# Will this change to a Trainium2 kernel pass its check?

The kernel runs 3 model parts in a row (loftr, citri, dsdec) on the 8 cores of one Trainium2 chip. It is written with Tile and Bass and kept as a source tree under src/, which a build step joins into one file. The check builds it, runs it in the instruction-level simulator with the race detector on, and compares the outputs with a reference. The source before the change passes.

## The change

~~~diff
--- a/src/common/exchange.py
+++ b/src/common/exchange.py
@@ -51,4 +51,19 @@
     store = k.nc.sync.dma_start(out=out[:, :], in_=every[:, :], cond=k.nc.sync.partition_id() == 0, max_dma_last_dim=512)
     order = mybir.DependencyInfo(mybir.DependencyClass.NoSync, mybir.DependencyReason.DATA)
     k.tc.add_manual_dep(store.ins, behind.name, order, reason="behind the loads")
+def debug(k, dbg, loc):
+    pool = k.nc.gpsimd
+    for arm in pool.switch_core_id(n=CHIP_ARMS):
+        rank = arm.logical % 8
+        if rank:
+            t = target(arm, 0)
+            n = bin(t["dma_engine_mask"]).count("1")
+            pool.remote_sem_update(remote_sem=dbg[rank], local_sem=loc, **t)
+            pool.wait_ge(loc, n)
+            for j in range(1, 8):
+                pool.nop().then_inc(dbg[j], engines(BY_CORE[j]))
+def debug_wait(k, dbg, engine):
+    for j in range(1, 8):
+        engine.wait_ge(dbg[j], engines(BY_CORE[j]))
+        engine.nop()
 
--- a/src/schedule.py
+++ b/src/schedule.py
@@ -118,10 +118,21 @@
 def run(k):
     n = first(k)
     state.gather(k)
+    k.tc.no_sync_barrier()
+    dbg = [[k.tc.alloc_semaphore(f"dbg{e}_{j}", fresh=True) for j in range(8)] for e in range(2)]
+    loc = [k.tc.alloc_semaphore(f"dloc{e}") for e in range(2)]
+    with k.tc.tile_critical(name="dbg", done={(k.mark[7], 1): [k.a.vr3[:]]}):
+        exchange.debug(k, dbg[0], loc[0])
+        k.nc.gpsimd.keepalive_nop([k.nc.gpsimd.lower_ap(k.a.vr3[:])])
+        k.nc.gpsimd.nop().then_inc(k.mark[7], 1)
+        exchange.debug_wait(k, dbg[0], k.nc.scalar)
+    k.tc.no_sync_barrier()
     n = second(k, n)
     gate.gather(k)
     k.tc.no_sync_barrier()
     with k.tc.tile_critical(name="rows", done={(k.mark[10], 1): [k.y0[:, :], k.a.y0r[:]]}):
+        exchange.debug(k, dbg[1], loc[1])
+        exchange.debug_wait(k, dbg[1], k.nc.scalar)
         out.send(k, k.y0[:, :], (), k.far[0], k.sent[0], k.own[0])
         k.nc.gpsimd.nop().then_inc(k.mark[10], 1)
     n = third(k, n)
~~~

## Review

The diff adds debug and debug_wait to src/common/exchange.py, using target, engines, BY_CORE and CHIP_ARMS. This look reads that file: how do the existing functions send remote increments, on which semaphores, and what does target return for an arm and a core?

~~~text
$ cat -n src/common/exchange.py | sed -n '1,60p'
1	from concourse import mybir
2	from concourse.libnrt import ArmIdentity
3	from concourse.replica_groups import get_dma_mask_from_physical
4	CHIP_ARMS = 128
5	EVERY = [list(range(8))]
6	def broadcast(tc, *moves):
7	    with tc.collective(replica_groups=EVERY, shared_outs=[dst for dst, _, _ in moves], sems=len(moves)) as cc:
8	        incs = [cc.remote_dma_broadcast_einops(dst, src, remote_sem=recv, **pattern) for (dst, src, pattern), recv in zip(moves, cc.sems)]
9	        for (dst, _, _), recv, inc in zip(moves, cc.sems, incs):
10	            cc.wait_inc(recv, inc, acquire=[dst])
11	GATHER = dict(repeat="R p f -> S p R f")
12	ARMS = 128
13	EVERY = [list(range(8))]
14	def broadcast(tc, *moves):
15	    with tc.collective(replica_groups=EVERY, shared_outs=[dst for dst, _, _ in moves], sems=len(moves)) as cc:
16	        incs = [cc.remote_dma_broadcast_einops(dst, src, remote_sem=recv, **pattern) for (dst, src, pattern), recv in zip(moves, cc.sems)]
17	        for (dst, _, _), recv, inc in zip(moves, cc.sems, incs):
18	            cc.wait_inc(recv, inc, acquire=[dst])
19	GATHER = dict(repeat="R p f -> S p R f")
20	def target(arm, rank, arms):
21	    pa = arms[arm.logical - arm.logical % 8 + rank]
22	    return dict(pid=pa.pnc, routing_id=pa.rid, dma_engine_mask=get_dma_mask_from_physical(arm.pa.phys, pa.phys))
23	ARMS = [ArmIdentity(k, n=CHIP_ARMS) for k in range(CHIP_ARMS)]
24	BY_CORE = {arm.logical: arm for arm in ARMS}
25	def target(arm, rank):
26	    pa = BY_CORE[arm.logical - arm.logical % 8 + rank].pa
27	    return dict(pid=pa.pnc, routing_id=pa.rid, dma_engine_mask=get_dma_mask_from_physical(arm.pa.phys, pa.phys))
28	def engines(arm):
29	    return bin(target(arm, 0)["dma_engine_mask"]).count("1")
30	def arrivals(count):
31	    (total,) = {sum(engines(BY_CORE[c + r]) for r in range(1, 8)) for c in range(0, CHIP_ARMS, 8)}
32	    return total * count
33	def to_rank0(k, places, ready, far, sent):
34	    pool = k.nc.gpsimd
35	    for arm in pool.switch_core_id(n=CHIP_ARMS):
36	        rank = arm.logical % 8
37	        if rank:
38	            for sem, value in ready:
39	                pool.wait_ge(sem, value)
40	            for dst, src in places[rank]:
41	                pool.remote_dma(dst, src, remote_sem=far, local_sem=sent, **target(arm, 0))
42	            pool.wait_ge(sent, engines(arm) * len(places[rank]))
43	            pool.nop().then_inc(far, arrivals(len(places[rank])))
44	def landed(k, every, far, count, own, mark):
45	    sp = k.nc.sync
46	    sp.clobber_nop([sp.lower_ap(every[:, :])])
47	    for sem, value in ((far, arrivals(count)), own):
48	        sp.wait_ge(sem, value)
49	    sp.nop().then_inc(mark, 1)
50	def store(k, every, out, behind):
51	    store = k.nc.sync.dma_start(out=out[:, :], in_=every[:, :], cond=k.nc.sync.partition_id() == 0, max_dma_last_dim=512)
52	    order = mybir.DependencyInfo(mybir.DependencyClass.NoSync, mybir.DependencyReason.DATA)
53	    k.tc.add_manual_dep(store.ins, behind.name, order, reason="behind the loads")
~~~

Lines 25-49 show that to_rank0 pairs a remote DMA with local_sem sent and a local increment of far on ranks 1-7, while landed waits far on the sync engine. The diff's other hunk is in run of src/schedule.py. This look asks what surrounds that hunk: where are k.mark, k.far, k.sent, k.own and a.vr3 set or used there?

~~~text
$ cat -n src/schedule.py | sed -n '70,149p'
70	        close(k, n, k.fin[1])
71	    return n
72	def third(k, n):
73	    a = k.a
74	    with section(k, 2, "01234567", "ident ones5 eps e2r sq sqb vc2 gl wex x3f x3 yT y0o y1T y1r x3q xg vc3 r3 r3c ones10 wq3 wkv qn qr turn wukT lat rot latT rotT "
75	                 "wgate wupg", (2, 1, a.kvs[:]), (3, 2, a.qs[:])):
76	        n = e = gate.excite(k, n)
77	        consts.warm(k, 0, 16)
78	        n = gate.forward(k, n)
79	        n = query3.norm(k, n)
80	        n = load3.pads(k, n)
81	        stream.run(k, load3.LAT[4], load3.fourth(k, (k.pe, e.pe)))
82	        n = q = query3.project(k, n, k.mark[2])
83	        n = query3.absorb(k, n, k.mark[3])
84	        n = o = out2.own(k, n)
85	        n = cache.latents(k, n, 3, ((2, 3, 4), (5, 6, 0)), ((k.act, q.act), (k.dve, q.dve), (k.mark[2], 1), (k.mark[3], 2)))
86	        n = cache.rotary(k, n, (7, 3, 5))
87	        n = out2.turn(k, n, o.dve)
88	        close(k, n, k.fin[2])
89	    return n
90	def fourth(k, n):
91	    with section(k, 3, "01234567", "ident eps qall qpad kvall latn lsq gc krt turn latT rotT lat0 P smx PT lat ctxT wuv wupg wdown3 fall y1r",
92	                 (4, 1, k.a.mixs[:]), (8, 1, k.y0[:, :]), rows=k.y1):
93	        n = final.blank(k, n)
94	        n = p = attend.pack(k, n)
95	        stream.run(k, load3.WUP, load3.fifth(k, (k.dve, p.dve)))
96	        out2.send(k, k.y1[:, :], (), k.far[1], k.sent[1], k.own[1])
97	        exchange.landed(k, k.y0, k.far[0], 3, (k.own[0], 48), k.mark[8])
98	        k.nc.tensor.wait_ge(k.act, p.act)
99	        k.nc.tensor.wait_ge(k.dve, p.dve)
100	        n = a = attend.scores(k, n, 0, 1)
101	        n = b = attend.scores(k, n, 1, 1)
102	        n = latent.run(k, n, k.small[10])
103	        k.nc.tensor.wait_ge(k.dve, n.dve)
104	        n = c = attend.scores(k, n, 0, 0)
105	        n = d = attend.scores(k, n, 1, 0)
106	        shifted = []
107	        for t, counts in enumerate(((a.pe, c.pe), (b.pe, d.pe))):
108	            n = softmax.shift(k, n, attend.spans(k, t), k.a.smx[:, t, :], SCALE, counts)
109	            shifted.append(n.dve)
110	        for t in range(2):
111	            n = w = attend.weights(k, n, t, shifted[t])
112	            n = e = softmax.divide(k, n, k.a.P[:, t, :], k.a.smx[:, t, :], w.act)
113	            n = attend.turn(k, n, t, e.dve)
114	        n = attend.context(k, n, k.small[10])
115	        n = attend.mix(k, n, k.mark[4])
116	        close(k, n, k.fin[3])
117	    return n
118	def run(k):
119	    n = first(k)
120	    state.gather(k)
121	    n = second(k, n)
122	    gate.gather(k)
123	    k.tc.no_sync_barrier()
124	    with k.tc.tile_critical(name="rows", done={(k.mark[10], 1): [k.y0[:, :], k.a.y0r[:]]}):
125	        out.send(k, k.y0[:, :], (), k.far[0], k.sent[0], k.own[0])
126	        k.nc.gpsimd.nop().then_inc(k.mark[10], 1)
127	    n = third(k, n)
128	    query3.scatter(k)
129	    n = fourth(k, n)
130	    ffn3.gather_mix(k)
131	    with section(k, 4, "4", "wo3 mixall", (5, 1, k.a.os[:]), (9, 1, k.y1[:, :])) as here:
132	        n = ffn3.oproj(k, n, k.mark[5])
133	        exchange.landed(k, k.y1, k.far[1], 2, (k.own[1], 32), k.mark[9])
134	        close(k, n, k.fin[4])
135	    exchange.store(k, k.y0, k.outs[0], here)
136	    exchange.store(k, k.y1, k.outs[1], here)
137	    ffn3.gather_o(k)
138	    with section(k, 5, "235", "oall x3 xn xnq vc3 xg2 ones11 eps r4 wgate wupg gt ut tt", (6, 1, k.a.hid3[:])):
139	        n = ffn3.norm(k, n)
140	        n = ffn3.gate(k, n, k.mark[6])
141	        close(k, n, k.fin[5])
142	    ffn3.gather_hidden(k)
143	    with section(k, 6, "014", "hidall wdown3 fall fs xn y2T y2r ident"):
144	        n = d = ffn3.down(k, n)
145	        final.send(k, d)
146	        n = final.total(k, n)
147	        close(k, n, k.fin[6])
148	    k.nc.sync.dma_start(out=k.outs[2][:, :], in_=k.a.y2r[:])
~~~

Lines 70-148 show mark[10] incremented inside the rows critical and marks 2-6, 8 and 9 passed onward, but no use of mark[7] or vr3. From the diff's done={(k.mark[7], 1): vr3}, this look asks which lines of src/ use mark[7], vr3, or allocate the marks and other semaphores.

~~~text
$ grep -rnE 'mark\[7\]|vr3|alloc_semaphore|mark\b.*range|\.mark *=|fresh' src
src/schedule.py:18:                 "vr2 vr2b vc2 gl vr3 gc csb", (0, 4, k.a.ssend[:])):
src/schedule.py:43:                 "wdown wsq wex y0c y0o y0r vr3 vc3 csb cs turn ub mu2 c2 c2q rs3 h3 gb2 hid2 yT ysum ysb wq3 wkv wuk wukT lat latT qs qpad lat0 PT wuv wo3",
src/common/arena.py:17:    ("vr3", [32, 128], BF), ("vc3", [128, 32], F32), ("turn", [64, 64], BF), ("gc", [6, 512], BF), ("cs", [64, 2], F32), ("csb", [64, 2], BF),
src/common/kernel.py:11:        self.pe, self.act, self.dve, self.pool = (tc.alloc_semaphore(f"at_{n}") for n in Counts._fields)
src/common/kernel.py:12:        self.ring = [tc.alloc_semaphore(f"ring{i}") for i in range(RING)]
src/common/kernel.py:13:        self.small = [tc.alloc_semaphore(f"small{i}") for i in range(12)]
src/common/kernel.py:14:        self.fin = [tc.alloc_semaphore(f"fin{i}") for i in range(9)]
src/common/kernel.py:15:        self.far = [tc.alloc_semaphore(f"far{i}", fresh=True) for i in range(3)]
src/common/kernel.py:16:        self.sent = [tc.alloc_semaphore(f"sent{i}") for i in range(3)]
src/common/kernel.py:17:        self.own = [tc.alloc_semaphore(f"own{i}") for i in range(2)]
src/common/kernel.py:20:        self.mark = [tc.alloc_semaphore(f"mark{i}") for i in range(11)]
src/dsdec/load.py:6:    consts.rows(sp, k.small[3], a.vr3, [ins["dsdec_g_a"], ins["dsdec_g_m"]])
src/dsdec/load.py:13:    return consts.turn(k, n, k.a.vr3, 32, 7, k.a.vc3[:])
~~~

The grep answers: no line of src/ has mark[7], kernel.py:20 allocates eleven marks, far is fresh but sent is not, and vr3 is listed at schedule.py:18 and 43 and loaded by dsdec/load.py:6. This look, following schedule.py:18 and 43, asks how section names and releases vr3 around the inserted critical.

~~~text
$ cat -n src/schedule.py | sed -n '1,71p'
1	from src.citri import conv, ffn, gate
2	from src.citri import load as load2
3	from src.citri import norm as norm2
4	from src.citri import out as out2
5	from src.common import consts, exchange, softmax, stream
6	from src.common.kernel import CLOSERS, START, close
7	from src.dsdec import attend, cache, final, latent
8	from src.dsdec import ffn as ffn3
9	from src.dsdec import load as load3
10	from src.dsdec import query as query3
11	from src.dsdec.config import SCALE
12	from src.loftr import kv, load, mlp, norm, oproj, out, query, state
13	def section(k, i, banks, names, *ready, rows=None):
14	    done = {(k.fin[i], CLOSERS): k.a.pick(names, banks) + ([rows[:, :]] if rows else [])} | {(k.mark[m], value): [tensor] for m, value, tensor in ready}
15	    return k.tc.tile_critical(name=f"section{i}", done=done)
16	def first(k):
17	    with section(k, 0, "01234567", "ident ones5 ones10 ones11 e0 eps edge x vr1 vr1b brow vc1 xh st1 mv1 rs1 hT neg ek kk vv qT sn sd wk wv wq wo wmup wmdown "
18	                 "vr2 vr2b vc2 gl vr3 gc csb", (0, 4, k.a.ssend[:])):
19	        load.start(k)
20	        n = consts.fixed(k, START)
21	        k.nc.tensor.wait_ge(k.dve, 1)
22	        consts.warm(k, 3, 60)
23	        n = h = norm.first(k, n)
24	        n = p = kv.project(k, n, 0, h)
25	        n = h = norm.second(k, n)
26	        n = kv.counts(k, n)
27	        n = kv.activate(k, n, 0, p.pe)
28	        n = p = kv.project(k, n, 1, h)
29	        n = kv.activate(k, n, 1, p.pe)
30	        n = kv.state(k, n, k.mark[0])
31	        n = query.project(k, n)
32	        n = load2.taps(k, n)
33	        n = load2.columns(k, n)
34	        n = load.columns(k, n)
35	        n = consts.means(k, n)
36	        n = state.blank(k, n)
37	        consts.warm(k, 3, 24)
38	        close(k, n, k.fin[0])
39	    return n
40	def second(k, n):
41	    a = k.a
42	    with section(k, 1, "01234567", "ident e0 ones5 ones10 eps edge sall sn sd qT neg mixT x brow wo x1b mu1 c1 c1q rs2 h2 gb1 vc1 vc2 diag wmup hid1 wmdown wup "
43	                 "wdown wsq wex y0c y0o y0r vr3 vc3 csb cs turn ub mu2 c2 c2q rs3 h3 gb2 hid2 yT ysum ysb wq3 wkv wuk wukT lat latT qs qpad lat0 PT wuv wo3",
44	                 (1, 3, a.e2s[:])):
45	        n = load3.columns(k, n)
46	        n = mlp.bias(k, n)
47	        n = norm2.bias(k, n)
48	        n = conv.diagonals(k, n, range(8))
49	        n = t = state.total(k, n)
50	        n = q = query.mix(k, n)
51	        n = o = oproj.run(k, n)
52	        n = mlp.norm(k, n)
53	        n = u = mlp.up(k, n)
54	        n = load3.turn(k, n)
55	        n = mlp.down(k, n)
56	        stream.run(k, load2.WUP, load2.second(k, t.pe, (q.pe, o.pe, u.pe, n.pe)))
57	        n = conv.edges(k, n)
58	        n = c = conv.run(k, n)
59	        n = r = out.turn(k, n)
60	        n = load3.blank(k, n)
61	        n = norm2.run(k, n, c.pe)
62	        n = u = ffn.up(k, n)
63	        stream.run(k, load3.WQ, load3.third(k, u.pe))
64	        n = out.copy(k, n, r.pe)
65	        n = ffn.down(k, n)
66	        n = gate.squeeze(k, n, k.mark[1])
67	        n = cache.keys(k, n)
68	        n = cache.latents(k, n, 0, ((3, 5, 7), (4, 6, 1)), ((k.act, n.act), (k.dve, n.dve)))
69	        consts.warm(k, 0, 20)
70	        close(k, n, k.fin[1])
71	    return n
~~~

Lines 13-15 make section list vr3 as done on fin[i] at CLOSERS, for section 0 and section 1, with the inserted critical between. The undecided point is the increment a remote update makes. This look asks where lib defines remote_sem_update, keepalive_nop, alloc_semaphore, the fresh flag and no_sync_barrier.

~~~text
$ grep -rnE 'remote_sem_update|def keepalive_nop|def clobber_nop|def alloc_semaphore|fresh\b|def no_sync_barrier|def switch_core_id|def tile_critical' lib/concourse
(library or docs, not printed)
~~~

The grep shows tile_rust.pyi:734-749, 824 and 849 hold alloc_semaphore, no_sync_barrier and tile_critical, bass.py:788 wraps remote_sem_update, and bass_interp.py:1545 mentions the semaphore-only case; it showed no definition of keepalive_nop. This look reads the first of these: what may a fresh semaphore count on, and what does a non-fresh one risk under remote increments?

~~~text
$ cat -n lib/concourse/tile_rust.pyi | sed -n '732,811p'
(library or docs, not printed)
~~~

This look searches the pages on the chip: how many increments does one remote_sem_update make on the remote and on the local semaphore?

~~~text
$ grep -rnE 'remote_sem_update|sem-only|semaphore-only' docs
(library or docs, not printed)
~~~

The stub at tile_rust.pyi:734-747 offers fresh=True for a semaphore raised from other cores, where this core has no means to place the first raises behind an earlier clear of the id; the docs lines did not show the count of a remote update. Following vr3 at dsdec/load.py:6, this look asks where small[3] is waited and which callers reach columns.

~~~text
$ grep -rnE 'small\[3\]|def rows|def columns|def turn|load3\.|CLOSERS|def close|keepalive|clobber_nop|^def start|free_semaphores' src
src/citri/load.py:18:def columns(k, n):
src/citri/out.py:8:def turn(k, n, dve):
src/schedule.py:6:from src.common.kernel import CLOSERS, START, close
src/schedule.py:14:    done = {(k.fin[i], CLOSERS): k.a.pick(names, banks) + ([rows[:, :]] if rows else [])} | {(k.mark[m], value): [tensor] for m, value, tensor in ready}
src/schedule.py:45:        n = load3.columns(k, n)
src/schedule.py:54:        n = load3.turn(k, n)
src/schedule.py:60:        n = load3.blank(k, n)
src/schedule.py:63:        stream.run(k, load3.WQ, load3.third(k, u.pe))
src/schedule.py:80:        n = load3.pads(k, n)
src/schedule.py:81:        stream.run(k, load3.LAT[4], load3.fourth(k, (k.pe, e.pe)))
src/schedule.py:95:        stream.run(k, load3.WUP, load3.fifth(k, (k.dve, p.dve)))
src/common/consts.py:33:def rows(engine, sem, tile, vectors):
src/common/consts.py:39:def turn(k, n, rows, count, bank, out):
src/common/exchange.py:46:    sp.clobber_nop([sp.lower_ap(every[:, :])])
src/common/kernel.py:21:def close(k, n, fin):
src/common/kernel.py:26:CLOSERS = 4
src/loftr/norm.py:16:def rows(k, n, t, act):
src/loftr/load.py:9:def start(k):
src/loftr/load.py:35:def columns(k, n):
src/loftr/out.py:3:def turn(k, n):
src/dsdec/attend.py:24:def turn(k, n, t, dve):
src/dsdec/load.py:6:    consts.rows(sp, k.small[3], a.vr3, [ins["dsdec_g_a"], ins["dsdec_g_m"]])
src/dsdec/load.py:7:    sp.dma_start(out=a.gc[:], in_=ins["dsdec_g_c"].rearrange("(o c) -> o c", o=1).broadcast_to([6, 512])).then_inc(k.small[3], 16)
src/dsdec/load.py:10:            sp.dma_start(out=a.csb[32 * h:32 * h + 32, i:i + 1], in_=ins[name].rearrange("o c -> c o")).then_inc(k.small[3], 16)
src/dsdec/load.py:11:def columns(k, n):
src/dsdec/load.py:12:    k.nc.tensor.wait_ge(k.small[3], 112)
src/dsdec/load.py:14:def turn(k, n):
src/dsdec/load.py:20:    nc.vector.wait_ge(k.small[3], 112)
src/dsdec/load.py:39:def columns_of(k, tile, name, *credits):
~~~

The grep shows small[3] incremented in dsdec/load.py:6-10 and waited to 112 at lines 12 and 20, and line 12 belongs to load3.columns in section 1 (schedule.py:45). Thus keepalive_nop on vr3 in the new critical may precede the load's arrival. This look asks where lib says what keepalive_nop and a remote update do to memory and counts.

~~~text
$ grep -rnE 'keepalive_nop|KeepAlive|keepalive|def remote_sem_update|clobber_nop' lib/concourse
(library or docs, not printed)
~~~

The grep points to bass_primitives_rust.pyi:177-180 for keepalive_nop and clobber_nop and to bass_core_rust.pyi:255 for remote_sem_update. The first decides whether the new critical accesses vr3. This look asks whether the operands of a keepalive_nop count as memory reads for the scheduler alone or also for the race detector.

~~~text
$ cat -n lib/concourse/bass_primitives_rust.pyi | sed -n '160,200p'
(library or docs, not printed)
~~~

Lines 177-182 give only signatures, so they did not show whether the operands count as accesses. That, and the pairing of a sem-only update at bass_interp.py:1545 with its increments, remains undecided. This look asks how the simulator handles no-op instructions and semaphore-only remote updates.

~~~text
$ grep -rnE 'InstNoOp|NoOp\b|InstNop|def visit.*[Nn]op|sem-only|sem_only|RemoteSem|remote_sem_update|check_reads|record_read|race_detector\.(read|access|on_)' lib/concourse/bass_interp.py
(library or docs, not printed)
~~~

The grep shows a comment on semaphore-only updates at bass_interp.py:1545 and tests of sem_only at 2361 and 2365, and it did not show how no-op operands are handled. Following bass_core_rust.pyi:255, found earlier, this look asks how many increments remote_sem_update gives dbg[rank] and loc per bit of the mask.

~~~text
$ cat -n lib/concourse/bass_core_rust.pyi | sed -n '255,331p'
(library or docs, not printed)
~~~

The stub at bass_core_rust.pyi:255-268 gives the remote and local semaphore arguments of remote_sem_update but no count per mask bit, so that question stays open, as does whether keepalive_nop counts as an access. Does the changed kernel pass the check, weighed against those two open points?

## Verdict

1. The change adds two debug exchanges: one in a new critical between state.gather and second, one at the head of rows. Ranks 1-7 update dbg[rank] on rank 0 and then raise their own dbg[1] to dbg[7]; scalar waits for each on all ranks.
2. Before, run had no such waits. exchange.py:33-49 uses the same pattern with far and sent.
3. Counts: rank 0 receives dbg[j] from rank j alone. Ranks 1-7 raise their own dbg locally, with no remote update aimed at them. Both reach engines(BY_CORE[j]) if a semaphore-only update adds one per mask bit, which is likely but was not read. Each debug call has its own dbg and loc.
4. Deadlock: in debug, pool waits for loc, raised by its own update; scalar waits for pool. The update sits after the gather and needs nothing from scalar's later work, so no cycle appears.
5. A fresh id has had no clear since the context opened (tile_rust.pyi:742-745), which suits the remote increments; loc is raised on its own core, like sent.
6. The greatest risk is vr3: its load raises small[3], and the printed waits are at dsdec/load.py:12 and 20, while keepalive_nop has no such wait. A run-time read there would be a data race. exchange.py:46 places a clobber_nop on every before the far wait, so nop operands likely are not run-time accesses. This stays open, weighed as likely harmless.

Forecast: passes.

## The check

~~~text
tile_stack_loftr_citri_dsdec.py: 34 modules, 1432 lines
Relative error of output 0 in the simulator: 2.718e-03
Relative error of output 1 in the simulator: 3.209e-03
Relative error of output 2 in the simulator: 4.540e-03
1 passed
~~~

## What the pass rests on

The check answered with a pass, so the changed kernel built and ran without a race report; it did not show why, nor how keepalive_nop operands are treated. On lines read in the diff, ranks 1-7 depend on their own pool increments of dbg[j]. Does the kernel still finish when those increments are removed and the pool nops remain?

In debug, each remote update names rank 0, so dbg[1] to dbg[7] on ranks 1-7 receive nothing from other cores. The local then_inc after the pool's wait on loc raises them to engines(BY_CORE[j]), the value that scalar awaits in debug_wait on every core. Without that increment, scalar on ranks 1-7 should wait for ever at its first wait on dbg0_1, while rank 0 gets its remote increments and likely stops later at an exchange that needs the others.

~~~diff
--- a/src/common/exchange.py
+++ b/src/common/exchange.py
@@ -61,7 +61,7 @@
             pool.remote_sem_update(remote_sem=dbg[rank], local_sem=loc, **t)
             pool.wait_ge(loc, n)
             for j in range(1, 8):
-                pool.nop().then_inc(dbg[j], engines(BY_CORE[j]))
+                pool.nop()
 def debug_wait(k, dbg, engine):
     for j in range(1, 8):
         engine.wait_ge(dbg[j], engines(BY_CORE[j]))
~~~

The expected failure is a deadlock of the run naming semaphores, with scalar on workers 2 to 8 waiting for dbg0_1; the build likely accepts the kernel, and no race report is expected before the stop.

~~~text
tile_stack_loftr_citri_dsdec.py: 34 modules, 1432 lines
E   concourse.bass_interp.DeadlockException: Deadlock detected!
Core 0 deadlocked waiting for Sem163 (dbg1_1), sem=0 is_ge 16 in I-3993: ACT EventSemaphore wait:S[dbg1_1]>=16 wait:S[dbg1_2]>=16  layer=timed_kernel
Core 0 deadlocked waiting for Sem102 (at_act), sem=84 is_ge 85 in I-4697:  PE EventSemaphore wait:S[ring3]>=32 wait:S[at_act]>=85  layer=timed_kernel
Core 0 deadlocked waiting for Sem101 (at_pe), sem=73 is_ge 74 in I-4768:  SP DMACopy wait:S[at_pe]>=74 out=[dt.bfloat16@timed_kernel/lat_215_set+8192:[[12288, 128], [1, 2048]]] in=[dt.bfloat16@dsdec_lat_past_set+1048576:[[2048, 128], [1, 2048]]] queue=qSPDynamicHW mode=Copy oob_is_err=True cce_op=AluOpType.bypass single_packet=False ant_dge_precooked=True  update:S[ring2]+=16 layer=timed_kernel
Core 0 deadlocked waiting for Sem172 (collective_1_88), sem=2 is_ge 16 in I-7472:  PL EventSemaphore wait:S[collective_1_88]>=16 wait:S[fin1]>=4  layer=timed_kernel
Core 0 deadlocked waiting for Sem172 (collective_1_88), sem=2 is_ge 16 in I-7475: DVE EventSemaphore wait:S[DMAHOSTGEN3_88]>=16 wait:S[collective_1_88]>=16  layer=timed_kernel
(cores stuck: [0, 1, 2, 3, 4, 5, 6, 7]; every core's waits and its program are in check.log)
1 failed
~~~

## Why

In src/common/exchange.py, debug sends each remote update to rank 0. On ranks 1-7 a local then_inc on the pool raises dbg[1] to dbg[7] to the values that scalar awaits in debug_wait, which has no rank condition. With that increment removed from both exchanges and the nops kept, the run deadlocked with cores 0 to 7 stuck. The printed waits are those of core 0, with scalar in the second exchange at dbg1_1, sem=0 against 16; those of cores 1 to 7 were not printed. The runs do not isolate the fresh choice, the wait on loc or keepalive_nop on vr3. Where remote increments went to rank 0 and the wait had no rank condition, as with far and dbg, the kernel passed with ranks 1-7 raising the semaphore locally, and deadlocked when dbg lost that increment.

Read before the verdict: src/common/exchange.py:1-60, src/schedule.py:70-149, src/schedule.py:1-71, lib/concourse/tile_rust.pyi:732-811, lib/concourse/bass_primitives_rust.pyi:160-200, lib/concourse/bass_core_rust.pyi:255-331.
